# Will this change to a Trainium2 kernel pass its check?

The kernel runs 3 model parts in a row (gptneo, yuan, nllbd) on the 8 cores of one Trainium2 chip. It is written with Tile and Bass and kept as a source tree under src/, which a build step joins into one file. The check builds it, runs it in the instruction-level simulator with the race detector on, and compares the outputs with a reference. The source before the change passes.

## The change

~~~diff
--- a/src/common/layout.py
+++ b/src/common/layout.py
@@ -53,7 +53,7 @@
     "p3": (5 * K, 3 * K, "self", "crossmix"),
     "pn3": (8 * K, 1536, "self", "crossmix"),
     "pt3": (10 * K, 1536, "selfmix", "crossmix"),
-    "hid3": (12 * K, 1 * K, "mlp", "mlp"),
+    **{f"hid3_{m}": (12 * K + 256 * m, 256, "mlp", "mlpout") for m in range(4)},
     "part3": (13 * K, 2 * K, "mlp", "final"),
     "blk3": (15 * K, 256, "final", "final"),
     "res_b": (16 * K, 2 * K, "mlp", "mlp"),
--- a/src/nllbd/memory.py
+++ b/src/nllbd/memory.py
@@ -1,4 +1,6 @@
+from functools import partial
 from src.common.env import BF16, P
+from src.common.pipe import Pipe, Step
 from src.common.turn import copy, scale_shift
 from src.nllbd.config import KT, MEM, RT
 class Memory:
@@ -6,12 +8,16 @@
 def turn(env, k):
     out = Memory()
     out.turned = env.sbuf("mem_t", [P, KT, MEM])
-    for r in range(RT):
-        bank = env.psum(f"mem_t{r}", [P, KT, P], BF16)
+    banks = [env.psum(f"mem_t{r}", [P, KT, P], BF16) for r in range(RT)]
+    def fill(r):
         cols = env.mem[:, r, :].rearrange("t (p j) -> t j p", j=KT)
         for j in range(KT):
-            env.nc.tensor.transpose(bank[:, j, :], cols[:, j, :], k.ident[:])
-        copy(env, r, out.turned[:, :, r * P : (r + 1) * P], bank[:])
+            last = env.nc.tensor.transpose(banks[r][:, j, :], cols[:, j, :], k.ident[:])
+        return last
+    def empty(r):
+        return copy(env, r, out.turned[:, :, r * P : (r + 1) * P], banks[r][:])
+    steps = [Step(banks[r], partial(fill, r), r % 2, partial(empty, r), r, out.turned) for r in range(RT)]
+    Pipe(env, "memory", 1).run(steps, [env.mem, k.ident])
     return out
 def keys_values(env, k, mem):
     nc = env.nc
--- a/src/nllbd/mlp.py
+++ b/src/nllbd/mlp.py
@@ -1,4 +1,6 @@
-from src.common.env import ALU, P
+from functools import partial
+from src.common.env import ACT, ALU, P
+from src.common.pipe import Pipe, Step
 from src.common.turn import copy
 from src.nllbd import attend
 from src.nllbd import fold as folding
@@ -13,34 +15,44 @@
 def norm(env, k, res):
     return attend.normed(env, k, [bank[:] for bank, _ in res], ("m_t0", "m_t1"))
 def run(env, k, res, h):
-    nc = env.nc
     res_b = env.sbuf("res_b", [P, D])
     for bank, at in res:
         copy(env, 1, res_b[:, at : at + bank.shape[1]], bank[:])
+    return _down(env, k, res_b, _up(env, k, h))
+def _up(env, k, h):
     banks = [env.psum(f"hid3_{b}", [P, 2, P]) for b in range(2)]
-    hid = env.sbuf("hid3", [P, MT, P])
-    bias = k.bias_up
-    for m in range(MT):
-        acc = banks[m // 2][:, m % 2, :]
+    hid = [env.sbuf(f"hid3_{m}", [P, P]) for m in range(MT)]
+    def fill(m):
         for j in range(KT):
-            nc.tensor.matmul(acc, env.w_upf3[:, j, m * P : (m + 1) * P], h[:, j, :], start=j == 0, stop=j == KT - 1)
-    out = [env.psum(f"part3_{c}", [P, 512]) for c in range(2)]
-    for c in range(2):
+            last = env.nc.tensor.matmul(
+                banks[m // 2][:, m % 2, :], env.w_upf3[:, j, m * P : (m + 1) * P], h[:, j, :], start=j == 0,
+                stop=j == KT - 1,
+            )
+        return last
+    def empty(m):
+        acc, bias = banks[m // 2][:, m % 2, :], k.bias_up[:, m : m + 1]
+        if m // 2:
+            return env.nc.scalar.activation(out=hid[m][:], in_=acc, func=ACT.Relu, bias=bias)
+        return env.nc.vector.tensor_scalar(out=hid[m][:], in0=acc, scalar1=bias, scalar2=0.0, op0=ALU.add, op1=ALU.max)
+    steps = [Step(banks[m // 2], partial(fill, m), m // 2, partial(empty, m), m // 2 * 2 + 1, hid[m]) for m in range(MT)]
+    Pipe(env, "mlp_up", 1).run(steps, [env.w_upf3, h], [k.stat])
+    return hid
+def _down(env, k, res_b, hid):
+    nc = env.nc
+    banks = [env.psum(f"part3_{c}", [P, 512]) for c in range(2)]
+    part = env.sbuf("part3", [P, D])
+    def fill(c):
         cols = slice(c * 512, (c + 1) * 512)
-        nc.tensor.matmul(out[c][:], k.ones_8[:], k.rows3[:, 2, cols], start=True, stop=False)
-        nc.tensor.matmul(out[c][:], k.ident_8[:], res_b[:, cols], start=False, stop=False)
-    for m in range(MT):
-        nc.vector.tensor_scalar(
-            out=hid[:, m, :], in0=banks[m // 2][:, m % 2, :], scalar1=bias[:, m : m + 1], scalar2=0.0, op0=ALU.add,
-            op1=ALU.max,
-        )
-    for c in range(2):
+        for each in (0, 1) if c == 0 else ():
+            early = slice(each * 512, (each + 1) * 512)
+            nc.tensor.matmul(banks[each][:], k.ones_8[:], k.rows3[:, 2, early], start=True, stop=False)
+            nc.tensor.matmul(banks[each][:], k.ident_8[:], res_b[:, early], start=False, stop=False)
         for m in range(MT):
-            nc.tensor.matmul(
-                out[c][:], hid[:, m, :], env.w_down3[:, m, c * 512 : (c + 1) * 512], start=False, stop=m == MT - 1
-            )
-    part = env.sbuf("part3", [P, D])
-    for c in range(2):
-        copy(env, c, part[:, c * 512 : (c + 1) * 512], out[c][:])
+            last = nc.tensor.matmul(banks[c][:], hid[m][:], env.w_down3[:, m, cols], start=False, stop=m == MT - 1)
+        return last
+    def empty(c):
+        return copy(env, c, part[:, c * 512 : (c + 1) * 512], banks[c][:])
+    steps = [Step(banks[c], partial(fill, c), c, partial(empty, c), c, part) for c in range(2)]
+    Pipe(env, "mlp_down", 1).run(steps, [res_b, *hid, env.w_down3, k.ones_8, k.ident_8, k.rows3])
     return part
 
--- a/src/yuan/probs.py
+++ b/src/yuan/probs.py
@@ -1,4 +1,6 @@
+from functools import partial
 from src.common.env import ACT, ALU, AXIS, F32, P
+from src.common.pipe import Pipe, Step
 from src.common.softmax import exp_row, minus_max
 from src.common.turn import copy
 from src.common.warm import warm
@@ -50,17 +52,19 @@
             out=out.pv[:, head, :], in_=q.v[:, head, :], func=ACT.Copy, scale=new[:, head : head + 1]
         )
     out.blk = env.sbuf("p_blk", [P, U, GROUPS, SEQS * HEADS])
-    for b in range(U // 2):
-        bank = env.psum(f"p_t{b}", [P, 2, HEADS, P])
+    _turn(env, k, out.blk)
+    return out
+def _turn(env, k, blk):
+    banks = [env.psum(f"p_t{b}", [P, 2, HEADS, P]) for b in range(U // 2)]
+    def fill(b):
         for u in range(2):
             for head in range(HEADS):
-                nc.tensor.matmul(
-                    bank[:, u, head, :], k.spread[:, head, 2 * b + u, :, :, :].rearrange("p a h s -> p (a h s)"),
-                    k.ident[:], start=True, stop=True,
-                )
-        copy(
-            env, b, out.blk[:, 2 * b : 2 * b + 2, :, :].rearrange("p u i (a h) -> p u (i a) h", h=HEADS),
-            bank[:].rearrange("p u h b -> p u b h"),
-        )
-    return out
+                rows = k.spread[:, head, 2 * b + u, :, :, :].rearrange("p a h s -> p (a h s)")
+                last = env.nc.tensor.matmul(banks[b][:, u, head, :], rows, k.ident[:], start=True, stop=True)
+        return last
+    def empty(b):
+        out = blk[:, 2 * b : 2 * b + 2, :, :].rearrange("p u i (a h) -> p u (i a) h", h=HEADS)
+        return copy(env, b, out, banks[b][:].rearrange("p u h b -> p u b h"))
+    steps = [Step(banks[b], partial(fill, b), b % 2, partial(empty, b), b, blk) for b in range(U // 2)]
+    Pipe(env, "probs", 1).run(steps, [k.spread, k.ident])
 
~~~

## Review

The diff imports Pipe and Step from src.common.pipe in memory.py, mlp.py and probs.py and replaces the sbuf tile hid3 by four tiles hid3_0 to hid3_3. This look asks where Pipe is defined, which other files use it, and with which arguments.

~~~text
$ grep -rnE 'Pipe\(|class Pipe|import Pipe|Step\(|class Step|hid3|mem_t|p_t[0-9{]|part3' src
src/gptneo/down.py:3:from src.common.pipe import Pipe, Step
src/gptneo/down.py:20:    steps = [Step(banks[n], partial(fill, n), n % 2, partial(empty, n), n, part) for n in range(4)]
src/gptneo/down.py:21:    Pipe(env, "down", 1).run(steps, [*env.w_down, *hid])
src/gptneo/up.py:3:from src.common.pipe import Pipe, Step
src/gptneo/up.py:24:    steps = [Step(banks[m // 4], partial(fill, m), 1, partial(empty, m), m // 4 * 4 + 3, hid[m]) for m in range(MT)]
src/gptneo/up.py:25:    Pipe(env, "up", 1).run(steps, [*env.w_up, h], [k.vecs1.tile])
src/nllbd/mlp.py:20:    banks = [env.psum(f"hid3_{b}", [P, 2, P]) for b in range(2)]
src/nllbd/mlp.py:21:    hid = env.sbuf("hid3", [P, MT, P])
src/nllbd/mlp.py:27:    out = [env.psum(f"part3_{c}", [P, 512]) for c in range(2)]
src/nllbd/mlp.py:42:    part = env.sbuf("part3", [P, D])
src/nllbd/memory.py:8:    out.turned = env.sbuf("mem_t", [P, KT, MEM])
src/nllbd/memory.py:10:        bank = env.psum(f"mem_t{r}", [P, KT, P], BF16)
src/common/pipe.py:2:class Step:
src/common/pipe.py:5:class Pipe:
src/common/layout.py:43:    "mem_t": (118 * K, 6 * K, "memory", "ln1"),
src/common/layout.py:56:    "hid3": (12 * K, 1 * K, "mlp", "mlp"),
src/common/layout.py:57:    "part3": (13 * K, 2 * K, "mlp", "final"),
src/common/layout.py:123:    **{f"p_t{i}": ((4, 5, 6, 7)[i], 1, "probs", "probs") for i in range(4)},
src/common/layout.py:129:    "mem_t0": (0, 1, "memory", "memory"),
src/common/layout.py:130:    "mem_t1": (1, 1, "memory", "memory"),
src/common/layout.py:131:    "mem_t2": (4, 1, "memory", "memory"),
src/common/layout.py:149:    "mem_t0": (0, 1, "memory", "memory"),
src/common/layout.py:150:    "mem_t1": (1, 1, "memory", "memory"),
src/common/layout.py:151:    "mem_t2": (2, 1, "memory", "memory"),
src/common/layout.py:165:    "hid3_0": (2, 1, "mlp", "mlp"),
src/common/layout.py:166:    "hid3_1": (3, 1, "mlp", "mlp"),
src/common/layout.py:167:    "part3_0": (4, 1, "mlpout", "mlpout"),
src/common/layout.py:168:    "part3_1": (0, 1, "mlpout", "mlpout"),
src/yuan/probs.py:54:        bank = env.psum(f"p_t{b}", [P, 2, HEADS, P])
src/yuan/outproj.py:6:from src.common.pipe import Pipe, Step
src/yuan/outproj.py:27:    steps = [Step(banks[n], partial(fill, n), n, partial(empty, n), n, part) for n in range(2)]
src/yuan/outproj.py:28:    Pipe(env, f"yo{half}", 1).run(steps, [mix, w])
src/yuan/keys.py:3:from src.common.pipe import Pipe, Step
src/yuan/keys.py:15:        self.pipe = Pipe(env, "keys")
src/yuan/keys.py:27:            steps.append(Step(bank, partial(self._fill, bank, c, i), ENGINES[n % 8], partial(self._empty, bank, k_t, n), i, k_t))
~~~

Pipe and Step are defined in src/common/pipe.py, and down.py, up.py, outproj.py and keys.py build pipes, the first three with a third argument 1. This look, from that definition line, asks what the arguments of Step and Pipe mean and which semaphores and critical sections run uses.

~~~text
$ cat -n src/common/pipe.py | sed -n '1,70p'
1	ENGINES = ("dve", "act")
2	class Step:
3	    def __init__(self, bank, fill, turn, empty, ready, out):
4	        self.bank, self.fill, self.turn, self.empty, self.ready, self.out = bank, fill, turn, empty, ready, out
5	class Pipe:
6	    def __init__(self, env, name, sets=2):
7	        self.env, self.name, self.runs = env, name, 0
8	        alloc = env.tc.alloc_semaphore
9	        self.sets = [{e: alloc(f"{name}_{e}{i}") for e in ("pe", *ENGINES)} for i in range(sets)]
10	    def run(self, steps, reads, empty_reads=()):
11	        nc, sem = self.env.nc, self.sets[self.runs % len(self.sets)]
12	        self.runs += 1
13	        with self.env.tc.tile_critical(name=f"{self.name}{self.runs}", done=self._done(sem, steps, reads, empty_reads)):
14	            for step in steps:
15	                step.fill().then_inc(sem["pe"], 1)
16	            seen = {0: -1, 1: -1}
17	            for step in steps:
18	                if step.ready > seen[step.turn]:
19	                    (nc.scalar if step.turn else nc.vector).wait_ge(sem["pe"], step.ready + 1)
20	                    seen[step.turn] = step.ready
21	                step.empty().then_inc(sem[ENGINES[step.turn]], 1)
22	    @staticmethod
23	    def _done(sem, steps, reads, empty_reads):
24	        done = {(sem["pe"], len(steps)): [t[:] for t in reads]}
25	        last, count = {}, {0: 0, 1: 0}
26	        for step in steps:
27	            count[step.turn] += 1
28	            for tile in (step.bank, step.out):
29	                last[id(tile), step.turn] = tile, count[step.turn]
30	        for turn, n in count.items():
31	            for tile in empty_reads if n else ():
32	                last[id(tile), turn] = tile, n
33	        for (_, turn), (tile, n) in last.items():
34	            done.setdefault((sem[ENGINES[turn]], n), []).append(tile[:])
35	        return done
~~~

Lines 13-35 of pipe.py show fills on sem pe, empties waiting on pe by turn, and a done map for the critical section holding the given reads, empty_reads, banks and outs; turn picks the engine that waits and the semaphore that empty raises. This look, from the layout.py hits, asks which banks and phases mem_t, p_t, hid3 and part3 get.

~~~text
$ cat -n src/common/layout.py | sed -n '100,179p'
100	    "gains_b": (122 * K + 768, 96, "load", "load"),
101	    "trig_b": (123 * K, 256, "load", "load"),
102	    "vec_rows3": (148 * K, 256, "values", "part"),
103	    "gains3_b": (207 * K + 544, 96, "probs", "ln3"),
104	}
105	BANKS = {
106	    "vec_t1": (2, 1, "load", "load"),
107	    "trig_t": (3, 1, "load", "load"),
108	    "vec_t3": (0, 1, "part", "part"),
109	    "x_t0": (0, 1, "norm", "norm"),
110	    "x_t1": (1, 1, "norm", "norm"),
111	    "up0": (2, 1, "up", "up"),
112	    "up1": (3, 1, "up", "up"),
113	    **{f"down{i}": (4 + i, 1, "down", "down") for i in range(4)},
114	    **{f"k_t{i}": (4 + i, 1, "keys0", "keys3") for i in range(4)},
115	    "y0": (0, 1, "sum0", "sum0"),
116	    "h_t0": (0, 1, "qkv", "qkv"),
117	    "h_t1": (1, 1, "qkv", "qkv"),
118	    "qk": (2, 1, "qkv", "rope"),
119	    "v": (3, 1, "qkv", "keys3"),
120	    "q_t": (0, 1, "rope", "rope"),
121	    "s_t": (0, 1, "keys2", "probs"),
122	    "s": (1, 1, "probs", "probs"),
123	    **{f"p_t{i}": ((4, 5, 6, 7)[i], 1, "probs", "probs") for i in range(4)},
124	    "mix": (3, 1, "values", "part"),
125	    "yo0": (4, 1, "part", "part"),
126	    "yo1": (5, 1, "part", "part"),
127	    "yo2": (0, 1, "crossfold", "crossfold"),
128	    "yo3": (1, 1, "crossfold", "crossfold"),
129	    "mem_t0": (0, 1, "memory", "memory"),
130	    "mem_t1": (1, 1, "memory", "memory"),
131	    "mem_t2": (4, 1, "memory", "memory"),
132	    "kc": (5, 1, "ln2", "cross"),
133	    "vc": (2, 1, "ln2", "cross"),
134	    "y1": (3, 1, "sum1", "sum1"),
135	    "res0": (6, 1, "selfmix", "mlp"),
136	    "res1": (7, 1, "selfmix", "mlp"),
137	    "res2": (5, 1, "selfmix", "mlp"),
138	    "fold_qkv": (2, 1, "ln1", "ln1"),
139	    "x3_t0": (0, 1, "self", "self"),
140	    "x3_t1": (1, 1, "self", "self"),
141	    "q3": (2, 1, "selfproj", "selfproj"),
142	    "k3": (3, 1, "selfproj", "selfproj"),
143	    "v3": (4, 1, "selfproj", "selfproj"),
144	    "s3_0": (0, 1, "selfmix", "selfmix"),
145	    "s3_1": (1, 1, "selfmix", "selfmix"),
146	    "p3_t": (2, 1, "selfmix", "selfmix"),
147	    "mix3": (3, 1, "selfmix", "selfmix"),
148	    "fold_cq": (3, 1, "crossfold", "crossfold"),
149	    "mem_t0": (0, 1, "memory", "memory"),
150	    "mem_t1": (1, 1, "memory", "memory"),
151	    "mem_t2": (2, 1, "memory", "memory"),
152	    "kc": (6, 1, "ln1", "self"),
153	    "vc": (7, 1, "ln1", "self"),
154	    "c_t0": (2, 1, "cross", "cross"),
155	    "c_t1": (3, 1, "cross", "cross"),
156	    "cq": (4, 1, "cross", "cross"),
157	    "cs_0": (2, 1, "crossmix", "crossmix"),
158	    "cs_1": (3, 1, "crossmix", "crossmix"),
159	    "cp_t": (4, 1, "crossmix", "crossmix"),
160	    "cmix": (0, 1, "crossmix", "crossmix"),
161	    "fold_up": (2, 1, "crossout", "crossout"),
162	    "y1b": (2, 1, "ln3", "ln3"),
163	    "m_t0": (0, 1, "ln3", "ln3"),
164	    "m_t1": (1, 1, "ln3", "ln3"),
165	    "hid3_0": (2, 1, "mlp", "mlp"),
166	    "hid3_1": (3, 1, "mlp", "mlp"),
167	    "part3_0": (4, 1, "mlpout", "mlpout"),
168	    "part3_1": (0, 1, "mlpout", "mlpout"),
169	    "blk3": (1, 1, "final", "final"),
170	    "warm_qkv": (1, 1, "keys1", "keys1"),
171	    "warm_probs": (2, 1, "probs", "probs"),
172	    "warm_ln1": (4, 1, "ln1", "ln1"),
173	    "warm_mix": (4, 1, "crossfold", "crossfold"),
174	    "warm_ln2": (4, 1, "ln2", "ln2"),
175	    "warm_cmix": (1, 1, "crossout", "crossout"),
176	    "warm_csoft": (1, 1, "crossmix", "crossmix"),
177	    "warm_ln3": (4, 1, "ln3", "ln3"),
178	    "warm_last": (2, 1, "final", "final"),
179	}
~~~

Lines 13-35 of pipe.py leave open which bytes of SBUF the outputs take. From the hunk at line 53 of layout.py, this look asks whether hid3_0 to hid3_3 at 12K, kept to mlpout, overlap another tile that is live then, and which phases the table lists.

~~~text
$ cat -n src/common/layout.py | sed -n '1,78p'
1	K = 1024
2	STAGES = (
3	    "load", "norm", "up", "down", "keys0", "sum0", "keys1", "qkv", "rope", "keys2", "keys3", "probs", "values", "part", "memory", "sum1",
4	    "ln1", "self", "selfproj", "selfmix", "crossfold", "ln2", "cross", "crossmix", "crossout", "ln3", "mlp", "mlpout", "final",
5	)
6	BUFFERS = {
7	    **{f"g_up{i}": (8 * K * i, 8 * K, "load", "up") for i in range(4)},
8	    **{f"g_down{i}": (32 * K + 8 * K * i, 8 * K, "load", "down") for i in range(4)},
9	    "x0": (104 * K, 2 * K, "load", "norm"),
10	    "x1": (106 * K, 2 * K, "load", "norm"),
11	    "xn": (108 * K, 4 * K, "norm", "norm"),
12	    "h": (112 * K, 4 * K, "norm", "up"),
13	    **{f"g_hid{m}": (116 * K + 256 * m, 256, "up", "down") for m in range(8)},
14	    "part": (118 * K, 4 * K, "down", "sum0"),
15	    **{f"w_{n}": (128 * K + 8 * K * i, 8 * K, "load", "qkv") for i, n in enumerate("qkv")},
16	    "y0_t": (112 * K, 4 * K, "qkv", "qkv"),
17	    "sq_junk": (116 * K, 4 * K, "qkv", "qkv"),
18	    "qk_s": (136 * K, 2 * K, "rope", "keys3"),
19	    "qk_cos": (138 * K, 2 * K, "rope", "keys3"),
20	    "qk_sin": (140 * K, 2 * K, "rope", "keys3"),
21	    "qk_rot": (142 * K, 2 * K, "rope", "keys3"),
22	    **{f"k_raw{i}": (152 * K + 8 * K * i, 8 * K, "load", "keys0") for i in range(3)},
23	    **{f"k_raw{i}": (56 * K - 8 * K * (i - 3), 8 * K, "keys0", "keys1") for i in (3, 4)},
24	    **{f"k_raw{i}": (152 * K + 8 * K * (i - 5), 8 * K, "sum0", "keys3" if i == 7 else "keys2") for i in (5, 6, 7)},
25	    **{f"k_t{i}": (64 * K + 8 * K * i, 8 * K, "keys0" if i < 5 else "keys1" if i < 6 else "keys2", "keys3") for i in range(8)},
26	    "s_t": (112 * K, 1 * K, "probs", "probs"),
27	    "p": (113 * K, 1 * K, "probs", "probs"),
28	    "spread": (148 * K, 4 * K, "rope", "probs"),
29	    "p_blk": (118 * K, 4 * K, "probs", "values"),
30	    "zeros": (205 * K + 544, 1 * K, "load", "final"),
31	    **{f"v_raw{i}": (8 * K * i, 8 * K, "qkv", "values") for i in range(8)},
32	    **{f"w_o_{i}": (128 * K + 4 * K * i, 4 * K, "keys2", "crossout") for i in range(2)},
33	    "mix_t": (125 * K + 512, 512, "values", "crossout"),
34	    "yo_part0": (32 * K, 2 * K, "part", "sum1"),
35	    "yo_part1": (34 * K, 2 * K, "crossfold", "final"),
36	    **{f"w_o3_{i}": (64 * K + 8 * K * i, 8 * K, "values", "selfmix") for i in range(2)},
37	    **{f"w_co3_{i}": (80 * K + 8 * K * i, 8 * K, "part", "crossmix") for i in range(2)},
38	    "w_up3": (96 * K, 8 * K, "part", "mlp"),
39	    "w_down3": (104 * K, 8 * K, "part", "mlp"),
40	    **{f"w_att3_{i}": (136 * K + 2 * K * i, 2 * K, "values", "cross") for i in range(4)},
41	    **{f"w_att3_{i}": (160 * K + 2 * K * (i - 4), 2 * K, "keys3", "ln1") for i in (4, 5)},
42	    "mem": (152 * K, 6 * K, "keys3", "memory"),
43	    "mem_t": (118 * K, 6 * K, "memory", "ln1"),
44	    "kc_t": (124 * K, 768, "self", "cross"),
45	    "vc": (124 * K + 768, 768, "self", "crossmix"),
46	    "rows3": (164 * K, 6 * K, "probs", "final"),
47	    "xn3": (0, 2 * K, "self", "mlp"),
48	    "h3": (2 * K, 2 * K, "self", "mlp"),
49	    "q3_t": (4 * K, 256, "self", "cross"),
50	    "k3_t": (4 * K + 256, 256, "self", "self"),
51	    "v3": (4 * K + 512, 256, "self", "selfmix"),
52	    "mix3": (4 * K + 768, 256, "selfmix", "crossmix"),
53	    "p3": (5 * K, 3 * K, "self", "crossmix"),
54	    "pn3": (8 * K, 1536, "self", "crossmix"),
55	    "pt3": (10 * K, 1536, "selfmix", "crossmix"),
56	    "hid3": (12 * K, 1 * K, "mlp", "mlp"),
57	    "part3": (13 * K, 2 * K, "mlp", "final"),
58	    "blk3": (15 * K, 256, "final", "final"),
59	    "res_b": (16 * K, 2 * K, "mlp", "mlp"),
60	    "wf3_0": (170 * K, 2 * K, "part", "selfproj"),
61	    "wf3_1": (172 * K, 2 * K, "part", "selfproj"),
62	    "wf3_2": (174 * K, 2 * K, "part", "selfproj"),
63	    "wf3_3": (158 * K, 2 * K, "crossfold", "cross"),
64	    "wf3_up": (40 * K, 8 * K, "crossout", "mlp"),
65	    "x_blk": (203 * K, 512, "load", "sum0"),
66	    "y0_blk": (203 * K + 512, 512, "sum0", "qkv"),
67	    "y0_own": (203 * K, 512, "qkv", "final"),
68	    "y1_blk0": (204 * K, 288, "sum1", "sum1"),
69	    "y1_blk1": (204 * K + 288, 256, "sum1", "final"),
70	    "v_new": (206 * K + 544, 1 * K, "qkv", "probs"),
71	    "q_bf": (144 * K, 512, "rope", "keys3"),
72	    "q_t": (204 * K + 544, 512, "qkv", "keys3"),
73	    "pv_new": (122 * K, 512, "probs", "values"),
74	    "dot_junk": (144 * K + 512, 512, "rope", "keys3"),
75	    "stat": (205 * K + 32, 256, "load", "final"),
76	    "rx_gptneo_parts": (176 * K, 4 * K, "load", "final"),
77	    "rx_gptneo_y": (180 * K, 4 * K, "load", "final"),
78	    "rx_yuan_parts0": (184 * K, 2 * K, "load", "final"),
~~~

Line 56 has the old hid3 at 12K to 13K, where the diff puts hid3_0 to hid3_3, and line 57 has part3 from 13K; lines 149-151 are later keys, so mem_t takes banks 0, 1 and 2. From the diff's names copy, bias_up, stat, spread, ident_8, this look asks where they are set, with the callers of the changed functions.

~~~text
$ grep -rnE 'def copy|def scale_shift|bias_up|\.stat\b|\.spread|ident_8|ones_8|mlp\.run|memory\.turn|def psum|def sbuf|w_upf3|rows3\b.*=|\.rows3' src
src/gptneo/prologue.py:21:    stats = layer_stats(env, k.stat, chunks, EPS)
src/nllbd/selfattn.py:10:    k.bias_qkv = k.stat[:, 52:55]
src/nllbd/selfattn.py:39:    attend.add_output(env, k, res, heads, env.w_o3, k.rows3[:, 0, :])
src/nllbd/cross.py:7:    k.bias_cq = k.stat[:, 47:48]
src/nllbd/cross.py:20:    attend.add_output(env, k, res, heads, env.w_co3, k.rows3[:, 1, :])
src/nllbd/mlp.py:7:    env.w_upf3 = env.sbuf("wf3_up", [P, KT, HID])
src/nllbd/mlp.py:9:        folding.rows(env, env.w_upf3, env.w_up3, k.gains3["nllbd_g_m"], j)
src/nllbd/mlp.py:10:    k.bias_up = k.stat[:, 48:52]
src/nllbd/mlp.py:12:    folding.biases(env, "fold_up", [(env.w_up3, m * P) for m in range(MT)], row, k.vecs3["nllbd_b_up"], k.bias_up)()
src/nllbd/mlp.py:22:    bias = k.bias_up
src/nllbd/mlp.py:26:            nc.tensor.matmul(acc, env.w_upf3[:, j, m * P : (m + 1) * P], h[:, j, :], start=j == 0, stop=j == KT - 1)
src/nllbd/mlp.py:30:        nc.tensor.matmul(out[c][:], k.ones_8[:], k.rows3[:, 2, cols], start=True, stop=False)
src/nllbd/mlp.py:31:        nc.tensor.matmul(out[c][:], k.ident_8[:], res_b[:, cols], start=False, stop=False)
src/nllbd/weights.py:20:    k.rows3 = env.sbuf("rows3", [1, 3, D])
src/nllbd/weights.py:21:    env.stream.group(k.rows3, [(k.rows3[:, i, :], row(n)) for i, n in enumerate(("b_o", "b_co", "b_down"))], queue)
src/nllbd/attend.py:7:    stats = layer_stats(env, k.stat, chunks, EPS) if parts is None else finish_stats(env, k.stat, parts, EPS)
src/nllbd/attend.py:35:    stat = lambda at, head: k.stat[:, at + head : at + head + 1]
src/schedule.py:66:        mem = memory.turn(env, k)
src/schedule.py:91:        part = mlp.run(env, k, res, h)
src/common/turn.py:18:def scale_shift(env, turn, out, in_, gain, bias):
src/common/turn.py:30:def copy(env, turn, out, in_):
src/common/arena.py:18:    def sbuf(self, name, shape, dtype):
src/common/arena.py:25:    def psum(self, name, shape, dtype):
src/common/consts.py:53:    k.stat = env.sbuf("stat", [P, 64], F32)
src/common/consts.py:54:    nc.vector.memset(k.stat[:, 63:64], -0.5)
src/common/consts.py:55:    for name, dtype, one in (("ident", BF16, 1.0), ("ident_f", F32, 1.0), ("ident_8", BF16, 0.125)):
src/common/consts.py:62:    for name, one in (("ones", 1.0), ("ones_8", 0.125)):
src/common/layout.py:88:    "ident_8": (205 * K + 288, 256, "load", "final"),
src/common/layout.py:90:    "ones_8": (201 * K + 256, 256, "load", "final"),
src/common/env.py:22:    def sbuf(self, name, shape, dtype=BF16):
src/common/env.py:24:    def psum(self, name, shape, dtype=F32):
src/yuan/probs.py:10:    k.spread = env.sbuf("spread", [P, HEADS, U, SEQS, HEADS, SUB])
src/yuan/probs.py:11:    nc.gpsimd.memset(k.spread[:].rearrange("p k u a h s -> p (k u a h s)"), 0.0)
src/yuan/probs.py:17:    nc, stat = env.nc, k.stat
src/yuan/probs.py:40:            out=k.spread[:, head, :, :, head, :],
src/yuan/probs.py:58:                    bank[:, u, head, :], k.spread[:, head, 2 * b + u, :, :, :].rearrange("p a h s -> p (a h s)"),
src/yuan/qkv.py:20:    rstd, rstd_q = rms_scale(env, k.stat, junk[:], flat, D, EPS, SCALE)
src/yuan/qkv.py:61:    s_new = k.stat[:, 32:34]
src/yuan/qkv.py:68:    out.s_new_minus = k.stat[:, 56:58]
~~~

Line 13 of pipe.py passes a done map to tile_critical, whose meaning src does not show. This look, from that line, asks where the library defines tile_critical and alloc_semaphore and how done and entry waits are handled there.

~~~text
$ grep -rnE 'tile_critical|alloc_semaphore|done=|done:' lib/concourse
(library or docs, not printed)
~~~

Line 10 of mlp.py shows bias_up as columns 48 to 51 of k.stat, and the library search pointed to tile_rust.pyi lines 849-854. This look, from that search, asks what waits tile_critical places at entry, what done must list, and whether the body runs uninterrupted.

~~~text
$ cat -n lib/concourse/tile_rust.pyi | sed -n '845,924p'
(library or docs, not printed)
~~~

Step.turn decides in pipe.py lines 19-21 which engine waits and which semaphore is raised. From the turn.py line of the search, this look asks which engine copy uses for a given turn and whether it returns one instruction.

~~~text
$ cat -n src/common/turn.py | sed -n '1,45p'
1	from src.common.env import ACT, ALU, BF16, P
2	def turn_columns(env, k, out, x, banks, gain=None, bias=None):
3	    nc = env.nc
4	    n = out.shape[1]
5	    cols = x.rearrange("t (p j) -> t j p", j=n)
6	    first = n // 2 if gain is not None or n > 8 else 5
7	    for b, (lo, hi) in enumerate(((0, first), (first, n))):
8	        bank = env.psum(banks[b], [P, hi - lo, P], BF16)
9	        for j in range(lo, hi):
10	            nc.tensor.transpose(bank[:, j - lo, :], cols[:, j, :], k.ident[:])
11	        if gain is None:
12	            copy(env, b, out[:, lo:hi, :], bank[:])
13	            continue
14	        for j in range(lo, hi):
15	            scale_shift(
16	                env, b, out[:, j, :], bank[:, j - lo, :], gain[:, j : j + 1], None if bias is None else bias[:, j : j + 1]
17	            )
18	def scale_shift(env, turn, out, in_, gain, bias):
19	    nc = env.nc
20	    if turn % 2:
21	        nc.scalar.activation(
22	            out=out, in_=in_, func=ACT.Identity, scale=1.0 if gain is None else gain, bias=0.0 if bias is None else bias
23	        )
24	    elif bias is None:
25	        nc.vector.tensor_scalar(out=out, in0=in_, scalar1=gain, scalar2=None, op0=ALU.mult)
26	    elif gain is None:
27	        nc.vector.tensor_scalar(out=out, in0=in_, scalar1=bias, scalar2=None, op0=ALU.add)
28	    else:
29	        nc.vector.tensor_scalar(out=out, in0=in_, scalar1=gain, scalar2=bias, op0=ALU.mult, op1=ALU.add)
30	def copy(env, turn, out, in_):
31	    if turn % 2:
32	        return env.nc.scalar.copy(out=out, in_=in_)
33	    return env.nc.vector.tensor_copy(out=out, in_=in_)
~~~

The callers of memory.turn and mlp.run are at lines 66 and 91 of schedule.py. From those lines, this look asks at which stage each changed function runs, whether it runs once, and what follows it before the next stage.

~~~text
$ cat -n src/schedule.py | sed -n '20,99p'
20	        k.vecs1.finish(k)
21	        consts.trig(env, k)
22	        hid = up.run(env, k, h)
23	        part = down.run(env, hid)
24	        for c in (3, 4):
25	            cache.load(c)
26	        parts = combine.send(env, xch, part)
27	        for c in range(3):
28	            cache.turn(c)
29	        for c in (5, 6, 7):
30	            cache.load(c)
31	        y0 = combine.total(env, k, xch, parts)
32	        for c in (3, 4):
33	            cache.turn(c)
34	        for c in range(6):
35	            vals.load(c)
36	        warm(env, k, "warm_qkv", 13)
37	        q = qkv.project(env, k, y0)
38	        qkv.scale(env, k, q)
39	        cache.turn(5)
40	        qkv.turn(env, k, q)
41	        qkv.operand(env, k, q)
42	        cache.turn(6)
43	        nllbd_weights.memory(env)
44	        outproj.load(env, 0)
45	        for c in (6, 7):
46	            vals.load(c)
47	        outproj.own_columns(env, y0)
48	        probs.prepare(env, k)
49	        sc = scores.Scores(env, q, cache)
50	        for c in range(6):
51	            sc.chunk(c)
52	        cache.turn(7)
53	        qkv.new_token(env, k, q)
54	        for c in (6, 7):
55	            sc.chunk(c)
56	        nllbd_weights.first(env)
57	        env.stream.store(env.outs[0][:, :], y0[:].rearrange("p r f -> p (r f)"))
58	        p = probs.run(env, k, q, sc.s_t)
59	        nllbd_weights.small(env, k)
60	        mix = vals.run(p)
61	        part0 = outproj.partial_sums(env, mix, 0)
62	        sent0 = outproj.send(xch, part0, 0)
63	        k.gains3.finish()
64	        selfattn.fold_weights(env, k)
65	        k.vecs3.finish(k)
66	        mem = memory.turn(env, k)
67	        y1, stats = outproj.total(env, k, xch, sent0, 0)
68	        selfattn.fold_biases(env, k)
69	        memory.keys_values(env, k, mem)
70	        warm(env, k, "warm_ln1", 6)
71	        nllbd_weights.second(env, xch.rx["yuan_y0"])
72	        h = selfattn.norm(env, k, y1, stats)
73	        memory.store(env, k, mem)
74	        res, heads = selfattn.run(env, k, xch, y1, h)
75	        nllbd_weights.third(env, heads)
76	        env.stream.store(env.outs[1][:, 0:1024].rearrange("p (r f) -> p r f", f=128), y1)
77	        part1 = outproj.partial_sums(env, mix, 1)
78	        cross.fold(env, k)
79	        warm(env, k, "warm_mix", 5)
80	        selfattn.finish(env, k, res, heads)
81	        sent1 = outproj.send(xch, part1, 1)
82	        warm(env, k, "warm_ln2", 7)
83	        heads = cross.run(env, k, xch, res, mem)
84	        nllbd_weights.fourth(env, heads)
85	        mlp.fold(env, k)
86	        warm(env, k, "warm_cmix", 5)
87	        cross.finish(env, k, res, heads)
88	        warm(env, k, "warm_ln3", 7)
89	        h = mlp.norm(env, k, res)
90	        y1b, _ = outproj.total(env, k, xch, sent1, 1)
91	        part = mlp.run(env, k, res, h)
92	        parts = xch.scatter("nllbd_parts", part[:])
93	        env.stream.store(env.outs[1][:, 1024:2048].rearrange("p (r f) -> p r f", f=128), y1b)
94	        warm(env, k, "warm_last", 5)
95	        final.run(env, k, xch, parts)
~~~

The printed lines did not show entry waits; turn.py lines 30-33 pair odd turns with nc.scalar and even with nc.vector, and schedule.py lines 58, 66 and 91 call each changed function once. This look, following tile_critical and alloc_semaphore from pipe.py, asks what docs says of entry waits, done and ids.

~~~text
$ grep -rnE 'tile_critical|done=|`done`|alloc_semaphore' docs
(library or docs, not printed)
~~~

The search pointed to programming-models/02-tile.md lines 118-173: Tile puts no waits among the instructions of a section body, values count from the entry, and left-out tensors matter. Entry waits with done remain unshown. This look, following that, asks how done orders entries, left-out tensors and one engine's own accesses.

~~~text
$ cat -n docs/trainium-docs/programming-models/02-tile.md | sed -n '116,175p'
(library or docs, not printed)
~~~

02-tile.md lines 151-160 answered: with done=, body instructions wait for prior work on what they touch, code after the section that relies on what the body did with a listed tile waits for that tile's value, and the drains stay if the map omits a tensor which the context writes or which alloc_sbuf_tensor_at placed. From the arena.py lines of the earlier search, this look asks how tiles are placed, whether stages are checked, and whether aliases are named apart.

~~~text
$ cat -n src/common/arena.py | sed -n '1,60p'
1	from src.common.layout import BANKS, BUFFERS, STAGES
2	BANK = 2048
3	SIZE = {"float32": 4, "bfloat16": 2}
4	def check():
5	    order = {s: i for i, s in enumerate(STAGES)}
6	    rows = [("sbuf", n, *r) for n, r in BUFFERS.items()] + [("psum", n, *r) for n, r in BANKS.items()]
7	    for i, (kind, name, at, size, first, last) in enumerate(rows):
8	        assert order[first] <= order[last], name
9	        for kind2, name2, at2, size2, first2, last2 in rows[:i]:
10	            bytes_meet = kind == kind2 and at < at2 + size2 and at2 < at + size
11	            lives_meet = order[first] <= order[last2] and order[first2] <= order[last]
12	            assert not (bytes_meet and lives_meet), f"{name} and {name2} share {kind} bytes while both live"
13	class Arena:
14	    def __init__(self, tc, stack):
15	        check()
16	        self._sbuf = stack.enter_context(tc.sbuf_pool(name="arena", bufs=1))
17	        self._psum = stack.enter_context(tc.psum_pool(name="banks", bufs=1))
18	    def sbuf(self, name, shape, dtype):
19	        at, size = BUFFERS[name][:2]
20	        need = SIZE[dtype.name] if hasattr(dtype, "name") else 4
21	        for n in shape[1:]:
22	            need *= n
23	        assert need <= size, f"{name} needs {need} bytes, the plan has {size}"
24	        return self._sbuf.tile(list(shape), dtype, name=name, tag=name, offset=at)
25	    def psum(self, name, shape, dtype):
26	        bank = BANKS[name][0]
27	        return self._psum.tile(list(shape), dtype, name=name, tag=name, offset=bank * BANK)
~~~

Lines 4-27 of arena.py answered: tiles come from two pools with offset and tag, and check compares stages and bytes within one kind. No printed line there names aliases. On these lines the listed hazards close, apart from the semaphore total and unprinted layout rows 79-99. Does the changed kernel pass the check?

## Verdict

1. The change moves the PE fills and the reads of the banks mem_t, p_t, hid3 and part3 into Pipe sections with done, and splits the sbuf tile hid3 into four tiles; the copies into res_b stay outside. Before, these accesses stood outside a Pipe section.
2. Now 02-tile.md 153 says that with done= body instructions still wait for prior work on their tensors, and code after the section that relies on what the body did with a listed tile waits for that tile's value; inside, the waits that the printed code itself places are those of pipe.py 19.
3. Engine: turn.py 30-33 puts odd turns on nc.scalar, even on nc.vector, matching r % 2, b % 2 and c. In mlp_up, m // 2 matches activation and tensor_scalar.
4. Counts: in mlp_up bank 0 is read after pe 2 and bank 1 after pe 4, behind both fills of each. In mlp_down fill(0) starts both banks; bank 1 is read after pe 2.
5. Done: outputs written by both engines are listed under both (pipe.py 26-34). The tiles read are listed; bias_up lies in k.stat (mlp.py 10), given as empty_reads.
6. Memory: hid3_m fills 12K to 13K, below part3; among printed rows nothing else lives there in mlp or mlpout. The later keys give mem_t banks 0, 1, 2; p_t has 4 to 7, part3 4 and 0. By the printed rows these banks meet no other bank of their stages; arena.py 5-12 asserts that no two rows of one kind share both bytes and stages.
7. The weightiest risk, an unlisted tile or wrong turn, is closed by 3 and 5. Open: the total of semaphores and layout rows 79-99, likely harmless.

Forecast: passes.

## The check

~~~text
tile_stack_gptneo_yuan_nllbd.py: 36 modules, 1353 lines
Relative error of output 0 in the simulator: 2.730e-03
Relative error of output 1 in the simulator: 4.047e-03
Relative error of output 2 in the simulator: 6.751e-03
1 passed
~~~

## What the pass rests on

The changed kernel passed, with errors from 2.730e-03 to 6.751e-03. Tile puts no wait among a section's own instructions (02-tile.md 118), so the ready value in pipe.py lines 18-19 is what separates the PE fills from the reads. Does the check fail when the wait for part3_1 is lowered from pe 2 to pe 1?

In mlp_down, step 1 copies part3_1 on nc.scalar after a wait for pe 2, which the last matmul of fill(1) raises. Tile puts no wait among the body's own instructions, so this count orders the copy behind those matmuls. With ready 0 the wait becomes pe 1, met after fill(0), while the matmuls of hid with w_down3 into part3_1 (PSUM bank 0) may still be to run. The copy then reads a bank that holds the bias and residual alone or is being written, and the race detector should report an unordered PE write and ACT read.

~~~diff
--- a/src/nllbd/mlp.py
+++ b/src/nllbd/mlp.py
@@ -52,7 +52,7 @@
         return last
     def empty(c):
         return copy(env, c, part[:, c * 512 : (c + 1) * 512], banks[c][:])
-    steps = [Step(banks[c], partial(fill, c), c, partial(empty, c), c, part) for c in range(2)]
+    steps = [Step(banks[c], partial(fill, c), c, partial(empty, c), 0, part) for c in range(2)]
     Pipe(env, "mlp_down", 1).run(steps, [res_b, *hid, env.w_down3, k.ones_8, k.ident_8, k.rows3])
     return part
 
~~~

Data race: the build succeeds, and the race detector stops the run with RaceCondition on part3_1, between a PE matmul of fill(1) and the scalar copy that now waits for pe 1.

~~~text
tile_stack_gptneo_yuan_nllbd.py: 36 modules, 1353 lines
E   concourse.bass_interp.WorkerRaceCondition: Worker process crashed during simulation: 1 (exit code 1), 2 (exit code 1), 3 (exit code 1), 4 (exit code 1), 5 (exit code 1), 6 (exit code 1), 7 (exit code 1), 8 (exit code 1)
E   Worker 1 raised bass_rust.PsumBankConflict: PSUM bank conflict (core 0): Activation READ(part3_1_2488) and the earlier PE WRITE(part3_1_2488) both use PSUM bank 0, partitions 0-31, and nothing orders them: the earlier instruction is PE instruction #1826 and engine Activation is only synchronized with PE instructions through #1824. Two engines may not access one 2048-byte PSUM bank within the same 32-partition quadrant at the same time, reads included and whether or not their bytes overlap (here partitions 0-127 on PE and 0-127 on Activation): the bank is one single-ported RAM per partition and the hardware does not arbitrate. On trn2 the NEFF runs to completion and NRT reports TRAINIUM_NC_ERROR_TYPE_PSUM_COLLISION (NRT_EXEC_COMPLETED_WITH_ERR, code 1004), a colliding read can return corrupted data and a colliding Activation or DVE write is mostly dropped; measured for every pairing of a PE write, an Activation read or write and a DVE read or write in one block, clean across quadrants and across banks. Order the two with a semaphore wait, or put them on different banks. (neuron-cc
E   Prior Instruction I-2501 :  PE Matmult out=[dt.float32@part3_1_2488_set:[[512, 128], [1, 512]]] in=[dt.bfloat16@w_down3_2305_set+1536:[[4096, 128], [1, 512]], dt.bfloat16@hid3_1_2439_set:[[128, 128], [1, 128]]] start_tensor_calc=False stop_tensor_calc=False tile_size=(128, 128) tile_position=(0, 0)  layer=timed_kernel
E   Current Instruction I-2507 : ACT TensorCopy wait:S[DVE_88]>=109 out=[dt.bfloat16@part3_2489_set+512:[[1024, 128], [1, 512]]] in=[dt.float32@part3_1_2488_set:[[512, 128], [1, 512]]]  update:S[mlp_down_act0]++1 layer=timed_kernel
E   Prior WRITE AP: PhysicalAccessPattern(ap=[[512, 128], [1, 512]], offset=0, dtype=dt.float32, dynamic_ap_info=None, memref='part3_1_2488', memsetref='part3_1_2488_set', shape_register=None, bass_ap=None)
E   Current READ AP: PhysicalAccessPattern(ap=[[512, 128], [1, 512]], offset=0, dtype=dt.float32, dynamic_ap_info=None, memref='part3_1_2488', memsetref='part3_1_2488_set', shape_register=None, bass_ap=None)
E   Prior Instruction Traceback:
E     File "test_sim_stack_gptneo_yuan_nllbd.py", line 1161, in test_tile_stack_gptneo_yuan_nllbd
E       _rtest()
E     File "test_sim_stack_gptneo_yuan_nllbd.py", line 867, in test_tile_stack_gptneo_yuan_nllbd
E       _ret = tile_stack_gptneo_yuan_nllbd_kernel(tc, ins, outs)
E     File "src/main.py:10, in tile_stack_gptneo_yuan_nllbd_kernel
E       schedule__run(env)
E     File "src/schedule.py:91, in schedule__run
E       part = nllbd_mlp__run(env, k, res, h)
E     File "src/nllbd/mlp.py:21, in nllbd_mlp__run
E       return nllbd_mlp___down(env, k, res_b, nllbd_mlp___up(env, k, h))
E     File "src/nllbd/mlp.py:56, in nllbd_mlp___down
E       common_pipe__Pipe(env, "mlp_down", 1).run(steps, [res_b, *hid, env.w_down3, k.ones_8, k.ident_8, k.rows3])
E     File "src/common/pipe.py:15, in run
E       step.fill().then_inc(sem["pe"], 1)
E     File "src/nllbd/mlp.py:51, in fill
E       last = nc.tensor.matmul(banks[c][:], hid[m][:], env.w_down3[:, m, cols], start=False, stop=m == nllbd_config__MT - 1)
E   Current Instruction Traceback:
E     File "test_sim_stack_gptneo_yuan_nllbd.py", line 1161, in test_tile_stack_gptneo_yuan_nllbd
E       _rtest()
E     File "test_sim_stack_gptneo_yuan_nllbd.py", line 867, in test_tile_stack_gptneo_yuan_nllbd
E       _ret = tile_stack_gptneo_yuan_nllbd_kernel(tc, ins, outs)
E     File "src/main.py:10, in tile_stack_gptneo_yuan_nllbd_kernel
E       schedule__run(env)
E     File "src/schedule.py:91, in schedule__run
E       part = nllbd_mlp__run(env, k, res, h)
E     File "src/nllbd/mlp.py:21, in nllbd_mlp__run
E       return nllbd_mlp___down(env, k, res_b, nllbd_mlp___up(env, k, h))
E     File "src/nllbd/mlp.py:56, in nllbd_mlp___down
E       common_pipe__Pipe(env, "mlp_down", 1).run(steps, [res_b, *hid, env.w_down3, k.ones_8, k.ident_8, k.rows3])
E     File "src/common/pipe.py:21, in run
E       step.empty().then_inc(sem[common_pipe__ENGINES[step.turn]], 1)
E     File "src/nllbd/mlp.py:54, in empty
E       return common_turn__copy(env, c, part[:, c * 512 : (c + 1) * 512], banks[c][:])
E     File "src/common/turn.py:32, in common_turn__copy
E       return env.nc.scalar.copy(out=out, in_=in_)
E   (The other workers' errors are in this exception's `raised`, and on stderr.)
1 failed
~~~

## Why

In mlp_down, pipe.py line 19 makes nc.scalar wait for pe 2, which the last matmul of fill(1) raises, before it copies PSUM tile part3_1. With ready 0 the wait became pe 1, and the check failed: Activation was synchronized with PE only through #1824, and nothing ordered its read of part3_1 behind PE write #1826, a matmul of fill(1). The runs isolate that one wait, not the done map, the other pipes' counts or the tile placement.

The verdict held; the try's forecast named RaceCondition, but worker 1 raised PsumBankConflict, inside WorkerRaceCondition.

In these runs the check failed when fill(0) already met the pe wait of the part3_1 copy, and passed when that wait needed the bank's last matmul; the source before the change, which passes, traces the copy after those matmuls.

Read before the verdict: src/common/pipe.py:1-70, src/common/layout.py:100-179, src/common/layout.py:1-78, lib/concourse/tile_rust.pyi:845-924, src/common/turn.py:1-45, src/schedule.py:20-99, docs/trainium-docs/programming-models/02-tile.md:116-175, src/common/arena.py:1-60.
